# Will this change to a Trainium2 kernel pass its check?

The kernel runs 3 model parts in a row (f5, fnetb, gmlpl) on the 8 cores of one Trainium2 chip. It is written with Tile and Bass and kept as a source tree under src/, which a build step joins into one file. The check builds it, runs it in the instruction-level simulator with the race detector on, and compares the outputs with a reference. The source before the change passes.

## The change

~~~diff
--- a/src/common/consts.py
+++ b/src/common/consts.py
@@ -42,6 +42,7 @@
         s.up("pool", nc.gpsimd.memset(self.ones[:, :], 1.0))
         s.keep(self.raw[:, :], self.all[:, :], self.ones[:, :], self.minus_half[:, :], by="pe dve pool")
     def fill_rest(self, nc, s):
-        s.up("dve", nc.vector.tensor_copy(self.all[:, 128:], self.raw_rest[:, :]))
-        s.keep(self.raw_rest[:, :], self.all[:, :], self.minus_half[:, :], by="pe dve pool")
+        s.up("act", nc.scalar.copy(self.all[:, 128:], self.raw_rest[:, :]))
+        s.keep(self.raw_rest[:, :], self.all[:, :], by="pe act")
+        s.keep(self.minus_half[:, :], by="pool")
 
--- a/src/f5/front.py
+++ b/src/f5/front.py
@@ -11,7 +11,8 @@
     norms.append(first.tile(1))
     first.scale(0, norms[0])
     s.wait(nc.tensor, silu)
-    modulate.part(nc, s, b, b.w_near, b.near_part, arena.bank(0, modulate.NEAR, at=384))
+    out = arena.bank(0, modulate.NEAR, at=384)
+    modulate.part(nc, s, b.near_part, out, modulate.product(nc, s, b, b.w_near, modulate.NEAR, out))
     first.scale(1, norms[1])
     rope.turn(nc, arena, s, b, consts, rope.spread(nc, s, b))
     s.keep(b.w_near[:, :], b.silu[:, :], b.silu16[:, :], b.x.all()[0], by="pe act dve pool")
@@ -26,12 +27,11 @@
     for a in range(4):
         first.turn(a)
     first.scale(KT - 1, norms[KT - 1])
-    far = modulate.part(nc, s, b, b.w_far, b.far_part, arena.bank(1, 48 - modulate.NEAR, at=384))
-    first.turn(4, {1: far})
+    first.turn(4)
     first.turn(5)
-    cols.turn(nc, s, arena.bank16(2, cols.n, at=768), consts)
+    cols.turn(nc, s, arena.bank16(2, cols.n, at=768), consts, by_act=True)
     consts.fill_rest(nc, s)
-    s.keep(b.w_far[:, :], b.silu16[:, :], *b.x.all(), by="pe act dve pool")
+    s.keep(*b.x.all(), by="pe act dve pool")
     first.keep("act dve pool")
     s.keep(*arena.banks(*range(8)), by="pe act dve")
 
--- a/src/f5/modulate.py
+++ b/src/f5/modulate.py
@@ -8,10 +8,12 @@
     s.wait(nc.vector, s.up("act", nc.scalar.activation(b.silu[:, :], cond, ACTF.Tanh, scale=0.5)))
     s.wait(nc.vector, s.up("dve", nc.vector.tensor_scalar(b.silu[:, :], b.silu[:, :], 1.0, 0.5, ALU.add, ALU.mult)))
     return s.up("dve", nc.vector.tensor_tensor(b.silu16[:, :], b.silu[:, :], cond, ALU.mult))
-def part(nc, s, b, w, dst, out):
-    for j in range(dst.shape[1]):
+def product(nc, s, b, w, n, out):
+    for j in range(n):
         last = nc.tensor.matmul(out[:, j : j + 1], w[:, j * 128 : (j + 1) * 128], b.silu16[:, :], start=True, stop=True)
-    s.wait(nc.vector, s.up("pe", last))
+    return s.up("pe", last)
+def part(nc, s, dst, out, mark):
+    s.wait(nc.vector, mark)
     return s.up("dve", nc.vector.tensor_copy(dst[:, :], out), dst[:, :])
 def total(nc, s, b, every, first, bias, scale):
     dst = b.mod[:, first : first + every.shape[2]]
--- a/src/f5/project.py
+++ b/src/f5/project.py
@@ -7,6 +7,8 @@
 HALF = T // 2
 BY_ACT = (1, 4, 6)
 def hidden(nc, arena, s, b, early, stream):
+    far = arena.bank(7, 48 - modulate.NEAR, at=384)
+    made = modulate.product(nc, s, b, b.w_far, 48 - modulate.NEAR, far)
     ready = modulate.total(nc, s, b, b.near, 0, early.col("b_mod", 0, modulate.NEAR), KD)
     s.wait(nc.vector, ready)
     stream.step(nc.vector)
@@ -15,10 +17,12 @@
     for k in range(KD):
         dst, src = by_position(b.hT[:, k, :]), by_row(arena.bank16(k, T))
         shift, scale = mod[:, k : k + 1], mod[:, 8 + k : 9 + k]
+        s.wait(nc.vector, *((made,) if k == 7 else ()))
         if k in BY_ACT:
             marks.append(s.up("act", nc.scalar.activation(dst, src, ACTF.Identity, bias=shift, scale=scale)))
         else:
             marks.append(s.up("dve", nc.vector.tensor_scalar(dst, src, scale, shift, ALU.mult, ALU.add)))
+    modulate.part(nc, s, b.far_part, far, made)
     return marks
 def queries_and_keys(nc, arena, s, b, marks):
     s.wait(nc.tensor, *marks[0:4])
@@ -89,6 +93,7 @@
         keep_values(nc, arena, s, b, g, v[g])
     s.keep(b.hT[:, :, :], b.wq[:, :, :], b.wk[:, :, :], b.wv[:, :, :], b.qraw[:, :], b.kraw[:, :], b.rot[:, :], b.rot2[:, :], b.q0[:, :], b.q1[:, :],
            b.k0[:, :], b.k1[:, :], b.v[:, :, :, :], by="pe act dve pool")
+    s.keep(b.w_far[:, :], b.silu16[:, :], by="pe")
     s.keep(b.near[:, :, :], b.mod[:, :], early.cols[:, :], b.cosT[:, :], b.sinT[:, :], cols.cols[:, :], consts.all[:, :], *arena.banks(*range(8)), by="pe act dve")
 def late(nc, s, b):
     q = rotated(nc, s, b, 0, slice(HALF, T), None)
--- a/src/schedule.py
+++ b/src/schedule.py
@@ -83,19 +83,19 @@
     weights = [loads.weights(f, ins, i) for i in range(2)]
     with tc.manual_schedule(engines=set(ORDERED)):
         first_loads(nc, stream, b, early, cols, consts, ins)
-        with open_to(tc, b.near[:, :, :], b.far[:, :, :], sems=2) as cc:
+        with open_to(tc, b.near[:, :, :]) as cc:
             with sections.open("front", "pe act dve pool") as s:
                 front.run(nc, arena, s, b, consts, early)
             gather_columns(cc, b.near, b.near_part)
             with sections.open("front", "pe act dve pool") as s:
                 front.run_rest(nc, arena, s, b, consts, cols)
-            gather_columns(cc, b.far, b.far_part, 1)
             keep_warm(nc, arena, sections, consts, 7, WARM_MOD, cols=128, at=384)
-        with open_to(tc, b.mixR[:, :, :]) as cc:
+        with open_to(tc, b.mixR[:, :, :], b.far[:, :, :], sems=2) as cc:
             stream.hold()
             stream.load(b.w_o.loads(ins["f5_w_o"]) + b.w_up.loads(ins["f5_w_up"]) + b.w_down.loads(ins["f5_w_down"]))
             with sections.open("project", "pe act dve pool") as s:
                 project.run(nc, arena, s, b, early, cols, consts, stream)
+            gather_columns(cc, b.far, b.far_part, 1)
             nc.gpsimd.memset(b.rows[:, :], 0.0)
             stream.together([(b.rows[0:1, n * D : (n + 1) * D], ins[w].unsqueeze(0)) for n, w in enumerate(("f5_b_o", "f5_b_down"))])
             me = nc.sync.partition_id()
~~~

## Review

The change moves the far product into project.hidden and the second gather into the later open_to block. Which files make up src, so that the places that decide memory, semaphores and order can be opened?

~~~text
$ wc -l src/*
    1 src/NAME
  206 src/build.py
   33 src/common/arena.py
   21 src/common/columns.py
   46 src/common/consts.py
   63 src/common/exchange.py
   24 src/common/norm.py
   26 src/common/pieces.py
   42 src/common/section.py
   28 src/common/stream.py
   21 src/common/warm.py
   94 src/f5/attention.py
   10 src/f5/config.py
   32 src/f5/ffn.py
   36 src/f5/front.py
   32 src/f5/ln1.py
   29 src/f5/modulate.py
   28 src/f5/norm2.py
   31 src/f5/oproj.py
   37 src/f5/plan.py
   96 src/f5/project.py
   24 src/f5/rope.py
   16 src/f5/tail.py
    7 src/fnetb/config.py
   29 src/fnetb/ffn.py
   22 src/fnetb/layer.py
   11 src/fnetb/loads.py
   26 src/fnetb/mix.py
   27 src/fnetb/norm1.py
   26 src/fnetb/norm2.py
   15 src/fnetb/partial.py
   26 src/fnetb/plan.py
   15 src/fnetb/tables.py
   20 src/fnetb/vectors.py
    6 src/gmlpl/config.py
   51 src/gmlpl/gate.py
   16 src/gmlpl/norm.py
   17 src/gmlpl/plan.py
   49 src/gmlpl/project.py
   23 src/gmlpl/tables.py
   19 src/gmlpl/total.py
   16 src/main.py
  191 src/schedule.py
 1588 total
~~~

The change adds a product in the section project and a gather after it, and the listing names src/common/section.py. What do lines 1 to 42 of src/common/section.py do for waits, counts, keeps and the close of a section?

~~~text
$ cat -n src/common/section.py | sed -n '1,42p'
1	from contextlib import contextmanager
2	LINES = ("pe", "act", "dve", "pool", "dma")
3	class Section:
4	    def __init__(self, sems):
5	        self.sems, self.count, self.done, self.kept = sems, dict.fromkeys(sems, 0), {}, []
6	    def up(self, line, ins, *final):
7	        step = 16 if line == "dma" else 1
8	        self.count[line] += step
9	        ins.then_inc(self.sems[line], step)
10	        mark = (self.sems[line], self.count[line])
11	        if final:
12	            self.done.setdefault(mark, []).extend(final)
13	        return mark
14	    def wait(self, engine, *marks):
15	        for mark in marks:
16	            if mark is not None:
17	                engine.wait_ge(*mark)
18	    def at(self, mark, *tensors):
19	        self.done.setdefault(mark, []).extend(tensors)
20	    def keep(self, *tensors, by):
21	        self.kept.append((tensors, by))
22	    def close(self):
23	        for line, n in self.count.items():
24	            if n:
25	                self.done.setdefault((self.sems[line], n), [])
26	        for tensors, by in self.kept:
27	            for line in by.split():
28	                self.done[(self.sems[line], self.count[line])].extend(tensors)
29	class Sections:
30	    def __init__(self, tc):
31	        self.tc, self.turn = tc, dict.fromkeys(LINES, 0)
32	        self.sems = {line: [tc.alloc_semaphore(f"{line}_{i}") for i in range(2)] for line in LINES}
33	    @contextmanager
34	    def open(self, name, lines):
35	        sems = {}
36	        for line in lines.split():
37	            sems[line] = self.sems[line][self.turn[line] % 2]
38	            self.turn[line] += 1
39	        s = Section(sems)
40	        with self.tc.tile_critical(name=name, done=s.done):
41	            yield s
42	            s.close()
~~~

src/f5/project.py is the place where the change puts the far product. Which banks and engines do hidden, queries_and_keys and the later functions of src/f5/project.py use, and in which order?

~~~text
$ cat -n src/f5/project.py | sed -n '1,80p'
1	from concourse import mybir
2	from src.f5 import modulate
3	from src.common.warm import warm
4	from src.f5.config import E, KD, KT, T, WARM_ROPE
5	from src.f5.rope import by_position, by_row
6	ALU, ACTF = mybir.AluOpType, mybir.ActivationFunctionType
7	HALF = T // 2
8	BY_ACT = (1, 4, 6)
9	def hidden(nc, arena, s, b, early, stream):
10	    ready = modulate.total(nc, s, b, b.near, 0, early.col("b_mod", 0, modulate.NEAR), KD)
11	    s.wait(nc.vector, ready)
12	    stream.step(nc.vector)
13	    s.wait(nc.scalar, ready)
14	    mod, marks = b.mod, []
15	    for k in range(KD):
16	        dst, src = by_position(b.hT[:, k, :]), by_row(arena.bank16(k, T))
17	        shift, scale = mod[:, k : k + 1], mod[:, 8 + k : 9 + k]
18	        if k in BY_ACT:
19	            marks.append(s.up("act", nc.scalar.activation(dst, src, ACTF.Identity, bias=shift, scale=scale)))
20	        else:
21	            marks.append(s.up("dve", nc.vector.tensor_scalar(dst, src, scale, shift, ALU.mult, ALU.add)))
22	    return marks
23	def queries_and_keys(nc, arena, s, b, marks):
24	    s.wait(nc.tensor, *marks[0:4])
25	    done = []
26	    for k in range(KD):
27	        s.wait(nc.tensor, marks[k])
28	        for part in range(2):
29	            for h in range(2):
30	                ins = nc.tensor.matmul(arena.bank(2 * part + h, HALF), (b.wq, b.wk)[part][:, k, :], b.hT[:, k, h * HALF : (h + 1) * HALF], start=k == 0, stop=k == KD - 1)
31	                if k == KD - 1:
32	                    done.append(s.up("pe", ins))
33	    return done
34	def values(nc, arena, s, b, marks, g):
35	    out = arena.bank(6 + g, 384)
36	    s.wait(nc.tensor, marks[6 + g])
37	    for i in range(3):
38	        a = 3 * g + i
39	        for k in range(KD):
40	            last = nc.tensor.matmul(out[:, i * 128 : (i + 1) * 128], b.hT[:, k, a * 128 : (a + 1) * 128], b.wv[:, k, :], start=k == 0, stop=k == KD - 1)
41	    return s.up("pe", last)
42	def keep_values(nc, arena, s, b, g, mark=None):
43	    dst = b.v[:, 3 * g : 3 * g + 3, :, 0:E]
44	    src = arena.bank(6 + g, 384).rearrange("p (i h e) -> p i h e", i=3, h=2)
45	    s.wait(nc.scalar, mark)
46	    return s.up("act", nc.scalar.copy(dst, src))
47	def raw(nc, arena, s, b, cols, part, h, done):
48	    dst, bias = ((b.qraw, "b_q"), (b.kraw, "b_k"))[part]
49	    s.wait(nc.scalar, done[2 * part + h])
50	    ins = nc.scalar.activation(dst[:, h * HALF : (h + 1) * HALF], arena.bank(2 * part + h, HALF), ACTF.Identity, bias=cols.col(bias), scale=1.0)
51	    return s.up("act", ins)
52	def swap(nc, arena, s, b, consts, part, h, made, free=None):
53	    src = (b.qraw, b.kraw)[part]
54	    s.wait(nc.tensor, made, free)
55	    return s.up("pe", nc.tensor.matmul(arena.bank((4, 2)[part] + h, HALF), consts.swap, src[:, h * HALF : (h + 1) * HALF], start=True, stop=True))
56	def sine(nc, arena, s, b, part, h, mark):
57	    tmp, at = (b.rot, b.rot2)[part], slice(h * HALF, (h + 1) * HALF)
58	    s.wait(nc.vector, mark)
59	    return s.up("dve", nc.vector.tensor_tensor(tmp[:, at], arena.bank((4, 2)[part] + h, HALF), b.sinT[:, at], ALU.mult))
60	def rotated(nc, s, b, part, at, mark):
61	    src, tmp = ((b.qraw, b.rot), (b.kraw, b.rot2))[part]
62	    turned = s.up("dve", nc.vector.tensor_tensor(src[:, at], src[:, at], b.cosT[:, at], ALU.mult))
63	    dsts = ((b.q0, b.q1), (b.k0, b.k1))[part]
64	    for engine in (nc.vector, nc.gpsimd):
65	        s.wait(engine, mark, turned)
66	    second = s.up("pool", nc.gpsimd.tensor_tensor(dsts[1][E:, at], tmp[E:, at], src[E:, at], ALU.add))
67	    return s.up("dve", nc.vector.tensor_tensor(dsts[0][0:E, at], tmp[0:E, at], src[0:E, at], ALU.add)), second
68	def prepare(nc, s, b):
69	    fills = ((b.v[:, :, :, E : E + 1], 1.0), (b.q0[E:, :], 0.0), (b.k0[E:, :], 0.0), (b.k0[E : E + 1, :], 1.0),
70	             (b.q1[0:E, :], 0.0), (b.k1[0:E, :], 0.0), (b.k1[0:1, :], 1.0))
71	    for dst, value in fills:
72	        s.wait(nc.gpsimd, s.up("pool", nc.gpsimd.memset(dst, value)))
73	def run(nc, arena, s, b, early, cols, consts, stream):
74	    prepare(nc, s, b)
75	    marks = hidden(nc, arena, s, b, early, stream)
76	    done = queries_and_keys(nc, arena, s, b, marks)
77	    k_raw = [raw(nc, arena, s, b, cols, 1, h, done) for h in range(2)]
78	    q_raw = [raw(nc, arena, s, b, cols, 0, h, done) for h in range(2)]
79	    k = [swap(nc, arena, s, b, consts, 1, h, k_raw[h]) for h in range(2)]
80	    v = [values(nc, arena, s, b, marks, 0)]
~~~

The change removes the far part of front.run_rest. What do lines 1 to 36 of src/f5/front.py place on the banks, and which waits do the old lines hold?

~~~text
$ cat -n src/f5/front.py | sed -n '1,36p'
1	from src.f5 import modulate, rope
2	from src.f5.config import KT
3	from src.f5.ln1 import FirstNorm
4	def run(nc, arena, s, b, consts, early):
5	    consts.fill(nc, s)
6	    early.turn(nc, s, arena.bank16(0, early.n), consts, consts.ready)
7	    s.wait(nc.gpsimd, consts.filled)
8	    first = FirstNorm(nc, arena, s, b, consts, 0)
9	    norms = [first.tile(0)]
10	    silu = modulate.silu_cond(nc, s, b, early)
11	    norms.append(first.tile(1))
12	    first.scale(0, norms[0])
13	    s.wait(nc.tensor, silu)
14	    modulate.part(nc, s, b, b.w_near, b.near_part, arena.bank(0, modulate.NEAR, at=384))
15	    first.scale(1, norms[1])
16	    rope.turn(nc, arena, s, b, consts, rope.spread(nc, s, b))
17	    s.keep(b.w_near[:, :], b.silu[:, :], b.silu16[:, :], b.x.all()[0], by="pe act dve pool")
18	    first.keep("act dve pool")
19	    s.keep(b.cs[:, :, :, :], b.cos2[:, :, :], b.sin2[:, :, :], *arena.banks(0, 6), by="pe act dve pool")
20	def run_rest(nc, arena, s, b, consts, cols):
21	    first, norms = FirstNorm(nc, arena, s, b, consts, 2), {}
22	    for a in range(2, KT):
23	        norms[a] = first.tile(a)
24	        if a > 2:
25	            first.scale(a - 1, norms[a - 1])
26	    for a in range(4):
27	        first.turn(a)
28	    first.scale(KT - 1, norms[KT - 1])
29	    far = modulate.part(nc, s, b, b.w_far, b.far_part, arena.bank(1, 48 - modulate.NEAR, at=384))
30	    first.turn(4, {1: far})
31	    first.turn(5)
32	    cols.turn(nc, s, arena.bank16(2, cols.n, at=768), consts)
33	    consts.fill_rest(nc, s)
34	    s.keep(b.w_far[:, :], b.silu16[:, :], *b.x.all(), by="pe act dve pool")
35	    first.keep("act dve pool")
36	    s.keep(*arena.banks(*range(8)), by="pe act dve")
~~~

Line 35 of src/f5/project.py puts values of g 1 on bank 6+g, which is bank 7, while the change reads far from bank 7 at 384 after marks[7]. The hazards now are the bank 7 overwrite against the far copy, and the consts.all keeps. What follows at lines 80 to 96?

~~~text
$ cat -n src/f5/project.py | sed -n '73,96p'
73	def run(nc, arena, s, b, early, cols, consts, stream):
74	    prepare(nc, s, b)
75	    marks = hidden(nc, arena, s, b, early, stream)
76	    done = queries_and_keys(nc, arena, s, b, marks)
77	    k_raw = [raw(nc, arena, s, b, cols, 1, h, done) for h in range(2)]
78	    q_raw = [raw(nc, arena, s, b, cols, 0, h, done) for h in range(2)]
79	    k = [swap(nc, arena, s, b, consts, 1, h, k_raw[h]) for h in range(2)]
80	    v = [values(nc, arena, s, b, marks, 0)]
81	    q = [swap(nc, arena, s, b, consts, 0, h, q_raw[h]) for h in range(2)]
82	    v.append(values(nc, arena, s, b, marks, 1))
83	    warm(nc, arena, consts, 0, WARM_ROPE)
84	    sine(nc, arena, s, b, 1, 0, k[0])
85	    rotated(nc, s, b, 1, slice(0, T), sine(nc, arena, s, b, 1, 1, k[1]))
86	    rotated(nc, s, b, 0, slice(0, HALF), sine(nc, arena, s, b, 0, 0, q[0]))
87	    sine(nc, arena, s, b, 0, 1, q[1])
88	    for g in range(2):
89	        keep_values(nc, arena, s, b, g, v[g])
90	    s.keep(b.hT[:, :, :], b.wq[:, :, :], b.wk[:, :, :], b.wv[:, :, :], b.qraw[:, :], b.kraw[:, :], b.rot[:, :], b.rot2[:, :], b.q0[:, :], b.q1[:, :],
91	           b.k0[:, :], b.k1[:, :], b.v[:, :, :, :], by="pe act dve pool")
92	    s.keep(b.near[:, :, :], b.mod[:, :], early.cols[:, :], b.cosT[:, :], b.sinT[:, :], cols.cols[:, :], consts.all[:, :], *arena.banks(*range(8)), by="pe act dve")
93	def late(nc, s, b):
94	    q = rotated(nc, s, b, 0, slice(HALF, T), None)
95	    s.keep(b.qraw[:, :], b.rot[:, :], b.cosT[:, :], by="dve pool")
96	    return q
~~~

Lines 9 to 22 of src/f5/project.py show hidden reading arena.bank16(k, T) for each k, bank 7 included. Which bytes of a bank do bank and bank16 of src/common/arena.py give, with at=384 for the far product and T columns for the transposed rows?

~~~text
$ cat -n src/common/arena.py | sed -n '1,33p'
1	from concourse import mybir
2	F32, BF16 = mybir.dt.float32, mybir.dt.bfloat16
3	BANK = 512
4	def nbytes(shape, dtype):
5	    n = 4 if dtype == F32 else 2
6	    for s in shape[1:]:
7	        n *= s
8	    return (n + 31) // 32 * 32
9	class Region:
10	    def __init__(self, at, size):
11	        self.at, self.end, self.next = at, at + size, at
12	    def take(self, shape, dtype):
13	        at = self.next
14	        self.next += nbytes(shape, dtype)
15	        assert self.next <= self.end, f"region overflows by {self.next - self.end} bytes"
16	        return at
17	class Arena:
18	    def __init__(self, nc, size):
19	        self.nc = nc
20	        block = nc.alloc_sbuf_tensor("arena", [128, size], mybir.dt.uint8)
21	        self.base, self.size = nc.lookup_mloc(block).addr, size
22	        self.psum = [nc.alloc_psum_tensor(f"banks{i}", [128, 2 * BANK], F32) for i in range(4)]
23	    def place(self, name, at, shape, dtype=BF16):
24	        assert 0 <= at and at + nbytes(shape, dtype) <= self.size, (name, at)
25	        return self.nc.alloc_sbuf_tensor_at(name, list(shape), dtype, offset=self.base + at)
26	    def bank(self, b, cols=BANK, rows=128, at=0):
27	        at += (b % 2) * BANK
28	        return self.psum[b // 2][:rows, at : at + cols]
29	    def bank16(self, b, cols=2 * BANK, rows=128, at=0):
30	        at += (b % 2) * 2 * BANK
31	        return self.psum[b // 2][:, :].bitcast(BF16)[:rows, at : at + cols]
32	    def banks(self, *numbers):
33	        return [self.psum[i][:, :] for i in sorted({b // 2 for b in numbers})]
~~~

Lines 29 and 30 of src/f5/front.py made turn 4 wait for the far copy on bank 1, which suggests a rule on banks beyond bytes. Which pages of docs speak of a PSUM bank accessed by two engines?

~~~text
$ grep -rnE 'same bank|same PSUM|PSUM bank|zero region|bank collision|bank conflict|per bank|whole bank|pending' docs
(library or docs, not printed)
~~~

The grep over docs pointed to docs/trainium-docs/memories/02-psum.md, where bank collisions are treated from line 11 on and checks near line 169. What does that page say the simulator and its race detector check on a PSUM bank?

~~~text
$ grep -rnE 'simulator|race detector|interpreter|detect|PSUM_COLLISION' docs/trainium-docs/memories/02-psum.md
(library or docs, not printed)
~~~

docs/trainium-docs/memories/02-psum.md, line 206, says that the race detector raises PsumBankConflict when two engines use one bank and quadrant with no order between them, whatever the bytes. Which pairs are exempt there?

~~~text
$ cat -n docs/trainium-docs/memories/02-psum.md | sed -n '183,228p'
(library or docs, not printed)
~~~

docs/trainium-docs/memories/02-psum.md lines 187 to 206 state the bank rule with no exemption for disjoint columns. PE waits for marks[7] at line 36 of project.py. Does a tile_critical body get any waits from Tile beyond those written, per docs/trainium-docs/programming-models/02-tile.md?

~~~text
$ grep -rnE tile_critical docs/trainium-docs/programming-models/02-tile.md
(library or docs, not printed)
~~~

The change splits the keep of consts.all and minus_half in fill_rest, and lets ACT copy. Which statements in src read or write b.far, b.far_part, b.w_far, b.silu16 or consts.minus_half?

~~~text
$ grep -rnE 'w_far|far_part|b\.far|silu16|minus_half|raw_rest|fill_rest|modulate\.part' src
src/gmlpl/norm.py:6:    norm = Norm(nc, s, EPS, g.stats[0:ROWS, :, :], g.mv[0:ROWS, :], g.rstd[0:ROWS, :], consts.minus_half[0:ROWS, :])
src/gmlpl/norm.py:16:    s.keep(g.xcat[:, :], g.stats[:, :, :], g.mv[:, :], g.rstd[:, :], consts.minus_half[:, :], by="dve pool")
src/gmlpl/gate.py:15:    power = s.up("pool", nc.gpsimd.tensor_tensor(g.vrstd[:, :, :], g.vmv[:, :, 1:2], consts.minus_half[:, :].unsqueeze(1).broadcast_to([128, KT, 1]), ALU.pow))
src/gmlpl/gate.py:51:    s.keep(g.vall[:, :, :], g.vmv[:, :, :], g.vrstd[:, :, :], consts.minus_half[:, :], by="act dve pool")
src/schedule.py:37:    stream.load([(b.w_near[:, :], w_mod[:, 0 : 2 * D]), x[2], (b.w_far[:, :], w_mod[:, 2 * D :])])
src/schedule.py:86:        with open_to(tc, b.near[:, :, :], b.far[:, :, :], sems=2) as cc:
src/schedule.py:92:            gather_columns(cc, b.far, b.far_part, 1)
src/schedule.py:111:            s.keep(b.far[:, :, :], b.mod[:, :], early.cols[:, :], consts.raw[:, :], *arena.banks(6), by="pe dve")
src/common/norm.py:4:    def __init__(self, nc, s, eps, parts, mv, rstd, minus_half):
src/common/norm.py:6:        self.parts, self.mv, self.rstd, self.minus_half = parts, mv, rstd, minus_half
src/common/norm.py:14:        self.ready = s.up("pool", nc.gpsimd.tensor_tensor(self.rstd, mv[:, 1:2], self.minus_half, ALU.pow))
src/common/consts.py:22:        self.raw_rest = arena.place("tables32", at([128, WIDTH - 128], F32), [128, WIDTH - 128], F32)
src/common/consts.py:27:        self.minus_half = arena.place("minus_half", at([128, 1], F32), [128, 1], F32)
src/common/consts.py:38:        return [(self.raw_rest[:, :], self.rest[:, :]), (self.order[:, :], token[:, :]), (self.index[:, :], index[:].partition_broadcast(128))]
src/common/consts.py:41:        self.filled = s.up("pool", nc.gpsimd.memset(self.minus_half[:, :], -0.5))
src/common/consts.py:43:        s.keep(self.raw[:, :], self.all[:, :], self.ones[:, :], self.minus_half[:, :], by="pe dve pool")
src/common/consts.py:44:    def fill_rest(self, nc, s):
src/common/consts.py:45:        s.up("dve", nc.vector.tensor_copy(self.all[:, 128:], self.raw_rest[:, :]))
src/common/consts.py:46:        s.keep(self.raw_rest[:, :], self.all[:, :], self.minus_half[:, :], by="pe dve pool")
src/fnetb/layer.py:11:    norm = Norm(nc, s, EPS, f.stats[:, :, :], f.mv[:, :], f.rstd[:, :], consts.minus_half[:, :])
src/fnetb/layer.py:22:           f.mixr[0][:, :], f.mixr[1][:, :], consts.minus_half[:, :], by="act dve pool")
src/fnetb/norm2.py:7:    norm = Norm(nc, s, EPS, f.stats2[:, :, :], f.mv2[:, :], f.rstd2[:, :], consts.minus_half[:, :])
src/fnetb/norm2.py:21:    s.keep(f.recv[0][:, :], f.recv[1][:, :], f.stats2[:, :, :], f.mv2[:, :], f.rstd2[:, :], consts.minus_half[:, :], f.z[:, :], f.gb[:, :], f.bb[:, :], by="dve pool")
src/f5/tail.py:6:    norm = Norm(nc, s, EPS, b.stats[0:OWN, 0, :, :], b.mv[0:OWN, 0, :], b.rstd[0:OWN, 0, :], consts.minus_half[0:OWN, :])
src/f5/tail.py:14:    s.keep(b.stats[:, :, :, :], b.mv[:, :, :], b.rstd[:, :, :], b.nbias[:, :, :], consts.minus_half[:, :], by="pe act dve pool")
src/f5/front.py:14:    modulate.part(nc, s, b, b.w_near, b.near_part, arena.bank(0, modulate.NEAR, at=384))
src/f5/front.py:17:    s.keep(b.w_near[:, :], b.silu[:, :], b.silu16[:, :], b.x.all()[0], by="pe act dve pool")
src/f5/front.py:29:    far = modulate.part(nc, s, b, b.w_far, b.far_part, arena.bank(1, 48 - modulate.NEAR, at=384))
src/f5/front.py:33:    consts.fill_rest(nc, s)
src/f5/front.py:34:    s.keep(b.w_far[:, :], b.silu16[:, :], *b.x.all(), by="pe act dve pool")
src/f5/modulate.py:10:    return s.up("dve", nc.vector.tensor_tensor(b.silu16[:, :], b.silu[:, :], cond, ALU.mult))
src/f5/modulate.py:13:        last = nc.tensor.matmul(out[:, j : j + 1], w[:, j * 128 : (j + 1) * 128], b.silu16[:, :], start=True, stop=True)
src/f5/modulate.py:22:    s.wait(nc.tensor, total(nc, s, b, b.far, NEAR, early.col("b_mod", NEAR, 48 - NEAR), 32))
src/f5/plan.py:19:        lay(region, w_near=([128, 2 * D], BF16), w_far=([128, 4 * D], BF16))
src/f5/plan.py:32:        lay(Region(*zones["f5"]), cs=([128, 2, KT, 32], BF16), cosT=([128, T], BF16), sinT=([128, T], BF16), near_part=([128, 16], F32), far_part=([128, 32], F32), _free=([128, 32], BF16),
src/f5/plan.py:35:            silu=([128, 1], F32), silu16=([128, 1], BF16), stats=([128, 2, 2, 6], F32), mv=([128, 2, 2], F32),
src/f5/ln1.py:11:        norm = Norm(nc, s, EPS, stats[:, n, :, :], mv[:, n, :], rstd[:, n, :], self.consts.minus_half[:, :])
~~~

Line 118 of docs/trainium-docs/programming-models/02-tile.md says Tile does not order the instructions of a tile_critical body against each other by waits of its own. Bank 7 therefore has a far read without an order before values. Does the check report that pair?

## Verdict

1. The change moves the far product from bank 1 in front.run_rest to bank 7 in project.hidden; DVE copies bank 7 to b.far_part after the k loop.
2. Before: front.py lines 29-30 passed the copy's mark to first.turn(4, {1: far}), so PE re-entered bank 1 only after the DVE read. Now hidden drops the mark that modulate.part returns.
3. Product against the k=7 row read: closed, DVE waits for made before k=7.
4. Constants: the all keep names PE and the new writer ACT; norm.py line 14 reads minus_half on Pool. Closed.
5. Decisive: values g=1 (project.py lines 35-36, 82) makes PE write bank 7, columns 0-383, after marks[7]. The DVE copy of columns 384-415 comes after that mark. PE's other waits are marks (24, 27, 36) and ACT's raw marks (54); ACT's waits are ready, done and v (13, 45, 49). No later DVE mark reaches PE or ACT. Bytes are disjoint, but when two engines use one bank and quadrant unordered, the race detector raises PsumBankConflict whatever the bytes (02-psum.md line 206), and Tile adds no waits of one instruction of a section's body for another. ACT's read in keep_values is likewise unordered. It fires.

Forecast: data race.

## The check

~~~text
tile_stack_f5_fnetb_gmlpl.py: 41 modules, 1432 lines
E   concourse.bass_interp.WorkerRaceCondition: Worker process crashed during simulation: 1 (exit code 1), 2 (exit code 1), 3 (exit code 1), 4 (exit code 1), 5 (exit code 1), 6 (exit code 1), 7 (exit code 1), 8 (exit code 1)
E   Worker 1 raised bass_rust.PsumBankConflict: PSUM bank conflict (core 0): PE WRITE(banks3) and the earlier DVE READ(banks3) both use PSUM bank 7, partitions 0-31, and nothing orders them: the earlier instruction is DVE instruction #44 and engine PE is only synchronized with DVE instructions through #43. Two engines may not access one 2048-byte PSUM bank within the same 32-partition quadrant at the same time, reads included and whether or not their bytes overlap (here partitions 0-127 on DVE and 0-127 on PE): the bank is one single-ported RAM per partition and the hardware does not arbitrate. On trn2 the NEFF runs to completion and NRT reports TRAINIUM_NC_ERROR_TYPE_PSUM_COLLISION (NRT_EXEC_COMPLETED_WITH_ERR, code 1004), a colliding read can return corrupted data and a colliding Activation or DVE write is mostly dropped; measured for every pairing of a PE write, an Activation read or write and a DVE read or write in one block, clean across quadrants and across banks. Order the two with a semaphore wait, or put them on different banks. (neuron-cc's scheduler fences such pairs, in a
E   Prior Instruction I-704 : DVE TensorCopy wait:S[pe_1]>=8 out=[dt.float32@timed_kernel/f5_far_part_161_set:[[32, 128], [1, 32]]] in=[dt.float32@banks3_set+896:[[1024, 128], [1, 32]]]  update:S[dve_0]++1 layer=timed_kernel
E   Current Instruction I-791 :  PE Matmult wait:S[dve_0]>=23 out=[dt.float32@banks3_set+512:[[1024, 128], [1, 128]]] in=[dt.bfloat16@timed_kernel/f5_wv_119_set:[[1024, 128], [1, 128]], dt.bfloat16@timed_kernel/f5_hT_120_set+384:[[6144, 128], [1, 128]]] start_tensor_calc=True stop_tensor_calc=False tile_size=(128, 128) tile_position=(0, 0)  layer=timed_kernel
E   Prior READ AP: PhysicalAccessPattern(ap=[[1024, 128], [1, 32]], offset=896, dtype=dt.float32, dynamic_ap_info=None, memref='banks3', memsetref='banks3_set', shape_register=None, bass_ap=None)
E   Current WRITE AP: PhysicalAccessPattern(ap=[[1024, 128], [1, 128]], offset=512, dtype=dt.float32, dynamic_ap_info=None, memref='banks3', memsetref='banks3_set', shape_register=None, bass_ap=None)
E   Prior Instruction Traceback:
E     File "test_sim_stack_f5_fnetb_gmlpl.py", line 1161, in test_tile_stack_f5_fnetb_gmlpl
E       _rtest()
E     File "test_sim_stack_f5_fnetb_gmlpl.py", line 867, in test_tile_stack_f5_fnetb_gmlpl
E       _ret = tile_stack_f5_fnetb_gmlpl_kernel(tc, ins, outs)
E     File "src/main.py:16, in tile_stack_f5_fnetb_gmlpl_kernel
E       schedule__run(tc, ins, outs)
E     File "src/schedule.py:97, in schedule__run
E       f5_project__run(nc, arena, s, b, early, cols, consts, stream)
E     File "src/f5/project.py:79, in f5_project__run
E       marks = f5_project__hidden(nc, arena, s, b, early, stream)
E     File "src/f5/project.py:25, in f5_project__hidden
E       f5_modulate__part(nc, s, b.far_part, far, made)
E     File "src/f5/modulate.py:17, in f5_modulate__part
E       return s.up("dve", nc.vector.tensor_copy(dst[:, :], out), dst[:, :])
E   Current Instruction Traceback:
E     File "test_sim_stack_f5_fnetb_gmlpl.py", line 1161, in test_tile_stack_f5_fnetb_gmlpl
E       _rtest()
E     File "test_sim_stack_f5_fnetb_gmlpl.py", line 867, in test_tile_stack_f5_fnetb_gmlpl
E       _ret = tile_stack_f5_fnetb_gmlpl_kernel(tc, ins, outs)
E     File "src/main.py:16, in tile_stack_f5_fnetb_gmlpl_kernel
E       schedule__run(tc, ins, outs)
E     File "src/schedule.py:97, in schedule__run
E       f5_project__run(nc, arena, s, b, early, cols, consts, stream)
E     File "src/f5/project.py:86, in f5_project__run
E       v.append(f5_project__values(nc, arena, s, b, marks, 1))
E     File "src/f5/project.py:44, in f5_project__values
E       last = nc.tensor.matmul(out[:, i * 128 : (i + 1) * 128], b.hT[:, k, a * 128 : (a + 1) * 128], b.wv[:, k, :], start=k == 0, stop=k == f5_config__KD - 1)
E   (The other workers' errors are in this exception's `raised`, and on stderr.)
1 failed
~~~

## Finding the cause

The check reported PE and DVE in bank 7: the DVE copy at src/f5/modulate.py line 17 and the PE write from src/f5/project.py line 86, PE waiting for dve_0 at 23. Which conflicts or races does check.log name, one pair or several?

~~~text
$ grep -rnE 'raised bass_rust|Conflict: |SemaphoreRace|RaceCondition: ' check.log
461:E   concourse.bass_interp.WorkerRaceCondition: Worker process crashed during simulation: 1 (exit code 1), 2 (exit code 1), 3 (exit code 1), 4 (exit code 1), 5 (exit code 1), 6 (exit code 1), 7 (exit code 1), 8 (exit code 1)
462:E   Worker 1 raised bass_rust.PsumBankConflict: PSUM bank conflict (core 0): PE WRITE(banks3) and the earlier DVE READ(banks3) both use PSUM bank 7, partitions 0-31, and nothing orders them: the earlier instruction is DVE instruction #44 and engine PE is only synchronized with DVE instructions through #43. Two engi
~~~

The output's pair of lines sits in src/f5/modulate.py and src/f5/project.py, where hidden drops the mark of the far copy. Where in src/f5/project.py, as changed, are the entries of marks and the result of modulate.part used?

~~~text
$ grep -rnE 'marks|modulate\.part|made' src/f5/project.py
11:    made = modulate.product(nc, s, b, b.w_far, 48 - modulate.NEAR, far)
16:    mod, marks = b.mod, []
20:        s.wait(nc.vector, *((made,) if k == 7 else ()))
22:            marks.append(s.up("act", nc.scalar.activation(dst, src, ACTF.Identity, bias=shift, scale=scale)))
24:            marks.append(s.up("dve", nc.vector.tensor_scalar(dst, src, scale, shift, ALU.mult, ALU.add)))
25:    modulate.part(nc, s, b.far_part, far, made)
26:    return marks
27:def queries_and_keys(nc, arena, s, b, marks):
28:    s.wait(nc.tensor, *marks[0:4])
31:        s.wait(nc.tensor, marks[k])
38:def values(nc, arena, s, b, marks, g):
40:    s.wait(nc.tensor, marks[6 + g])
56:def swap(nc, arena, s, b, consts, part, h, made, free=None):
58:    s.wait(nc.tensor, made, free)
79:    marks = hidden(nc, arena, s, b, early, stream)
80:    done = queries_and_keys(nc, arena, s, b, marks)
84:    v = [values(nc, arena, s, b, marks, 0)]
86:    v.append(values(nc, arena, s, b, marks, 1))
~~~

The log names one pair on core 0, the DVE read and the PE write of bank 7, and the grep showed that line 25 of project.py drops the copy's mark while line 40 waits for marks[7]. Does the kernel pass once values of g 1 waits for the copy's mark?

The check names a PsumBankConflict in bank 7: the DVE copy into b.far_part (project.py line 25, modulate.py line 17) and the first matmul of values with g 1 (project.py lines 44 and 86). That matmul follows a wait for dve_0 at 23, the mark of k=7 from line 24, but the copy is DVE's next instruction, #44 against #43 known to PE, and hidden drops the mark that modulate.part returns. The columns are disjoint (far at 896, values from 512 in banks3), yet the bank is one. The change set it off by putting far in bank 7 with arena.bank(7, ..., at=384) and leaving the wait of values at marks[6 + g]; in front.py the old turn(4, {1: far}) had held PE for the copy.

~~~diff
--- a/src/f5/project.py
+++ b/src/f5/project.py
@@ -22,7 +22,7 @@
             marks.append(s.up("act", nc.scalar.activation(dst, src, ACTF.Identity, bias=shift, scale=scale)))
         else:
             marks.append(s.up("dve", nc.vector.tensor_scalar(dst, src, scale, shift, ALU.mult, ALU.add)))
-    modulate.part(nc, s, b.far_part, far, made)
+    marks.append(modulate.part(nc, s, b.far_part, far, made))
     return marks
 def queries_and_keys(nc, arena, s, b, marks):
     s.wait(nc.tensor, *marks[0:4])
@@ -37,7 +37,7 @@
     return done
 def values(nc, arena, s, b, marks, g):
     out = arena.bank(6 + g, 384)
-    s.wait(nc.tensor, marks[6 + g])
+    s.wait(nc.tensor, marks[6 + 2 * g])
     for i in range(3):
         a = 3 * g + i
         for k in range(KD):
~~~

The kernel likely passes: values of g 0 still waits for marks[6], and values of g 1 waits for marks[8], the copy's mark, which follows marks[7] on the same DVE semaphore. PE then enters bank 7 after the far copy, and ACT's later read of bank 7 is ordered through PE.

~~~text
tile_stack_f5_fnetb_gmlpl.py: 41 modules, 1432 lines
Relative error of output 0 in the simulator: 2.490e-03
Relative error of output 1 in the simulator: 4.624e-03
Relative error of output 2 in the simulator: 6.190e-03
1 passed
~~~

The fix was run again with one part left out at a time (lines of the changed kernel):
- src/f5/project.py:25: needed; without it: E   IndexError: list index out of range
- src/f5/project.py:40: needed; without it: E   concourse.bass_interp.WorkerRaceCondition: Worker process crashed during simulation: 1 (exit code 1), 2 (exit code 1), 3 (exit code 1), 4 (exit code 1), 5 (exit code 1), 6 (exit code 1), 7 (exit c

## Why

The change put the far product in bank 7 at column 384, and DVE copied it to b.far_part at line 25 of the changed src/f5/project.py, after the row read of k=7. In values with g 1, PE wrote columns 0 to 383 of that bank after waiting for marks[7], which precedes the copy. The run raised PsumBankConflict: PE was synchronized with DVE through #43, while the copy was #44. With the copy's mark appended as marks[8] and awaited by values with g 1, the kernel passed; without the edit of line 40 a WorkerRaceCondition came back.

To carry away: where the kernel passed, PE's next write into the far product's bank waited for the copy's own mark (turn(4, {1: far}) before, marks[8] after); where PsumBankConflict was raised, it waited for the preceding DVE mark.

Read before the verdict: src/common/section.py:1-42, src/f5/project.py:1-80, src/f5/front.py:1-36, src/f5/project.py:73-96, src/common/arena.py:1-33, docs/trainium-docs/memories/02-psum.md:183-228.
